# Will this change to a Trainium2 kernel pass its check?

The kernel runs 3 model parts in a row (bertb, ebf, cerebras) on the 8 cores of one Trainium2 chip. It is written with Tile and Bass and kept as a source tree under src/, which a build step joins into one file. The check builds it, runs it in the instruction-level simulator with the race detector on, and compares the outputs with a reference. The source before the change passes.

## The change

~~~diff
--- a/src/bertb/ffn.py
+++ b/src/bertb/ffn.py
@@ -68,7 +68,7 @@
         self.there["x1T", i] = (norms.turn0, norms.turn1)[i](k, y, self.there["normed", i])
         self.free[2] = self.there["x1T", i][0]
         if i:
-            pad(k, 4, 30)
+            pad(k, 4, 60)
             self.free |= dict.fromkeys((3, 4, 5), (k.s.att["ex"], ATT["ex"]))
             self.free[0] = self.there["normed", 1][1]
     def up(self, i, h):
@@ -112,11 +112,11 @@
             op = accumulate(k.nc, halves(k, i, DOWN[i])[b], [(t["hidT"][:, h, COLS[i]], part)], start=False, stop=h == 23)
         if h == 23 or (i == 0 and h % 6 == 5):
             y.up("pe", op)
-    def run(self, late_pads, following):
+    def run(self, late_pads, ebf):
         k, y, self.late_pads = self.k, self.y, late_pads
         for step, i, h in FLOW[3:]:
-            if step == "next":
-                following()
+            if step in ebf:
+                ebf[step]()
             elif step in ("project", "turn"):
                 getattr(self, step)(i)
             else:
--- a/src/bertb/plan.py
+++ b/src/bertb/plan.py
@@ -43,8 +43,8 @@
     return hid | A.table(arena, A.WORK, A.END, first + over_xs + ffn)
 PROJECT_AT = 23
 TURN_AT, UP_AT = 16, 20
-NEXT_AT = 18
-BESIDE = 12
+NEXT_AT, KEYS_AT = 13, 20
+BESIDE = 4
 def flow():
     out = [("vec", 1, 0), ("project", 1, 0), ("turn", 1, 0)]
     up0 = [("up", 0, h) for h in range(24)]
@@ -55,12 +55,12 @@
         if x >= UP_AT:
             out += up0[(x - UP_AT) * BESIDE // (48 - UP_AT) : (x - UP_AT + 1) * BESIDE // (48 - UP_AT)]
     for h in range(24):
-        out += [("next", 0, 0)] * (h == NEXT_AT) + up0[BESIDE + h : BESIDE + h + 1] + [("down", 0, h)]
+        out += [("next", 0, 0)] * (h == NEXT_AT) + [("keys", 0, 0)] * (h == KEYS_AT) + up0[BESIDE + h : BESIDE + h + 1] + [("down", 0, h)]
     return out
 def raises(step, tile, h):
     if step == "down":
         return int(h % 24 == 23 if tile else h % 6 == 5)
-    return {"vec": 3, "project": 1 + tile, "turn": 2, "next": 2, "up": 1}[step]
+    return {"vec": 3, "project": 1 + tile, "turn": 2, "next": 2, "keys": 8, "up": 1}[step]
 PE_PROJECT, PE_ATTEND, PE_VEC = 1, 18, 21
 FLOW, AFTER = flow(), {}
 PE_END = PE_VEC
--- a/src/cerebras/mlp.py
+++ b/src/cerebras/mlp.py
@@ -21,10 +21,10 @@
     norm.rstd(nc, s, dve + 1, stat, 128, base, EPS, t["par"])
     nc.vector.wait_ge(s.pool, pool + 1)
     rows, src = t["xhat4"][:, i, :].rearrange("p (r c) -> p r c", r=8), t["row_all"][:, :, i, 0:COLS]
-    nc.vector.tensor_scalar(rows[:, 0:4], src[:, 0:4], col(norm.MEAN), col(norm.RSTD), ALU.subtract, ALU.mult).then_inc(s.dve, 1)
+    nc.vector.tensor_scalar(rows[:, 0:5], src[:, 0:5], col(norm.MEAN), col(norm.RSTD), ALU.subtract, ALU.mult).then_inc(s.dve, 1)
     norm.shift_op(nc, s, pool + 1, stat, 128, base)
     nc.scalar.wait_ge(s.pool, pool + 2)
-    norm.normalize(nc, s, rows[:, 4:8], src[:, 4:8], stat, 128, base)
+    norm.normalize(nc, s, rows[:, 5:8], src[:, 5:8], stat, 128, base)
 def turn(k, n, i):
     nc, s, t = k.nc, k.s, k.t
     gain, bias = cols(t["vec"], column("cerebras_g_m"), 12), cols(t["vec"], column("cerebras_b_m"), 12)
--- a/src/ebf/norm_in.py
+++ b/src/ebf/norm_in.py
@@ -9,8 +9,8 @@
     norm.stats(nc, s, y.n.dve, halves(x), t["stat"], LOC, 16, EPS, t["par"])
     norm.apply(nc, s, y.n.dve + 4, y.n.pool + 1, t["xhat"][:], x, t["stat"], LOC, 16)
     y.add(dve=5, pool=1)
-    y.wait(nc.tensor, y.at("dve"), y.at("act"))
-    transpose.to_psum(nc, s, k.arena, t["xhat"], t["ident"], LOC, (0, 1))
+    y.wait(nc.tensor, y.at("dve"))
+    transpose.to_psum(nc, s, k.arena, t["xhat"], t["ident"], LOC, (6, 7))
     y.add(pe=2)
     nc.vector.wait_ge(s.pe, y.n.pe - 1)
     nc.scalar.wait_ge(s.pe, y.n.pe)
@@ -18,8 +18,8 @@
     for out, g, b in (("haT", "ebf_g_a", "ebf_b_a"), ("hgT", "ebf_g_g", "ebf_b_g")):
         outs = [t[out][:, c, :] for c in range(6)]
         gain, bias = cols(t["vec"], column(g), 6), cols(t["vec"], column(b), 6)
-        transpose.out_dve(nc, s, k.arena, outs, gain, bias, LOC, 0)
-        transpose.out_act(nc, s, k.arena, outs, gain, bias, LOC, 1)
+        transpose.out_dve(nc, s, k.arena, outs, gain, bias, LOC, 6)
+        transpose.out_act(nc, s, k.arena, outs, gain, bias, LOC, 7)
         y.add(dve=3, act=3)
         marks.append((y.at("dve"), y.at("act")))
     return marks
--- a/src/ebf/plan.py
+++ b/src/ebf/plan.py
@@ -10,8 +10,7 @@
         out += [("product", 2 * p - 2)] * (p > 0) + [("score", p + 1)] * (p < 5) + [("turn", 2 * p)]
         out += local[p : p + 1] + [("product", 2 * p - 1)] * (p > 0) + [("turn", 2 * p + 1)]
     return out + [("product", 10), ("product", 11)]
-PE_KEYS = before.PE_END
-PE_GATE = PE_KEYS + 8
+PE_GATE = before.PE_END
 PE_QUERIES = PE_GATE + 27
 PE_ATTEND = PE_QUERIES + 6
 ATTEND = attend_flow()
@@ -77,10 +76,10 @@
     part = lambda b, done, *own: Unit(f"ebf_in{b}", [128, 6, D], by_chunks(w("in", D * b, D * b + D), 3), PE_GATE + done, *own)
     values, attended = before.PE_VEC, before.AFTER["turn", 1, 0]
     out = [
-        Unit("ebf_k", [128, 6, D], by_chunks(w("k", 0, D), 3), PE_KEYS + 7),
+        Unit("ebf_k", [128, 6, D], by_chunks(w("k", 0, D), 3), before.AFTER["keys", 0, 0] - 2),
         part(2, 6, (A.WORK + 15392, values)),
         part(3, 12, (A.WORK + 24608, values)),
-        Unit("ebf_v", [128, 6, D], by_chunks(w("v", 0, D), 3), PE_GATE, (A.WORK + 4608, attended)),
+        Unit("ebf_v", [128, 6, D], by_chunks(w("v", 0, D), 3), before.AFTER["keys", 0, 0], (A.WORK + 4608, attended)),
         bias(0), part(0, 19), part(1, 26),
         Unit("ebf_q", [128, 6, D], by_chunks(w("q", 0, D), 3), PE_ATTEND),
         bias(1),
--- a/src/ebf/project.py
+++ b/src/ebf/project.py
@@ -4,10 +4,10 @@
 from src.common.vec import column
 from src.ebf.config import LOC, OWN, own
 from src.ebf.plan import B_V
-def keys_values(k, y, turned):
+def keys_values(k, y, turned, left):
     nc, s, t = k.nc, k.s, k.t
     stream.arrived(nc.tensor, s, k.u["ebf_k"])
-    y.wait(nc.tensor, *turned)
+    y.wait(nc.tensor, *turned, y.at("act"))
     keys = []
     for m in range(6):
         keys.append(key(k, y, m, keys[m - 2] if m >= 2 else None))
@@ -19,7 +19,7 @@
             y.wait(nc.tensor, y.up("dve", op))
     stream.arrived(nc.tensor, s, k.u["ebf_v"])
     nc.tensor.wait_ge(s.first["row1"], 48)
-    y.wait(nc.tensor, y.at("pool"))
+    y.wait(nc.tensor, y.at("pool"), *left)
     return keys[4:], [value(k, y, b) for b in range(2)]
 def key(k, y, m, free):
     nc, t = k.nc, k.t
--- a/src/schedule.py
+++ b/src/schedule.py
@@ -79,12 +79,15 @@
     stream.load(nc, s, units[2:upto])
     nc.sync.wait_ge(s.keys, exchange.ARRIVED)
     stream.load(nc, s, units[upto:])
-    marks = []
-    def following():
+    turned = []
+    def norms_of_tile1():
         y.n = taps.select(k, norms.norm_m1(k, y.n, [bertb_plan.AFTER["down", 1, x] for x in (23, 47)]))
-        marks.extend(norm_in.emit(k, y))
-    flow.run(x1_pads, following)
-    return y, marks
+        turned.extend(norm_in.emit(k, y))
+    def keys():
+        ebf_project.send(k, y, *ebf_project.keys_values(k, y, *turned))
+        turned.append(y.n.dve)
+    flow.run(x1_pads, {"next": norms_of_tile1, "keys": keys})
+    return y, turned[-1]
 def early_loads(k, pid):
     early = [u for u in k.u.values() if not u.after]
     step = lambda lo, hi: stream.load(k.nc, k.s, early[lo:hi])
@@ -101,10 +104,7 @@
     step(8, 10)
     k.nc.sync.wait_ge(k.s.rx["mix0a"], 16)
     step(10, 11)
-def ebf(k, y, normed, pid):
-    keys, values = ebf_project.keys_values(k, y, normed[0])
-    ready = y.n.dve
-    ebf_project.send(k, y, keys, values)
+def ebf(k, y, ready, pid):
     n = y.n
     n = norms.norm_m0(k, n, bertb_plan.PE_END)
     normed = n.dve
~~~

## Review

Which banks do halves and the pad at line 71 of src/bertb/ffn.py touch, and what do the free marks order?

~~~text
$ cat -n src/bertb/ffn.py | sed -n '1,80p'
1	from src.bertb import norms
2	from src.bertb.config import LOC, WIDE
3	from src.bertb.plan import AFTER, ATT, B_DOWN, B_O, FLOW, PE_END
4	from src.common import hidden, stream, vec
5	from src.common.mm import accumulate, cols, pad, pair
6	from src.common.types import ACT
7	from src.common.vec import column
8	from src.ebf import taps
9	COLS = (slice(0, 64), slice(64, WIDE))
10	TOKENS = (slice(0, 64), slice(64, LOC))
11	PROJECT, UP, DOWN = (1, 0), ((3, 5, 0, 2), (3, 4, 5, 0)), (4, 6)
12	EARLY = 6
13	def halves(k, i, bank):
14	    if i:
15	        return [pair(k.arena, bank, 128)[:, b] for b in range(2)]
16	    return [k.arena.bank(bank, 64, 384, row0=64 * b) for b in range(2)]
17	def pads(k, y):
18	    y.wait(k.nc.gpsimd, y.at("pool"))
19	    for name in ("recv", "hidT"):
20	        y.up("pool", k.nc.gpsimd.memset(k.t[name][:, :, LOC:], 0.0))
21	def late_pads(k, y):
22	    y.wait(k.nc.gpsimd, (k.s.pe, AFTER["turn", 1, 0]))
23	    return [y.up("pool", k.nc.gpsimd.memset(ap, 0.0)) for ap in (k.t["x1T"][:, :, LOC:], k.t["rows1"][:])]
24	class Flow:
25	    def __init__(self, k, y, pads):
26	        self.k, self.y, self.pads, self.free, self.there, self.bias = k, y, pads, {}, {}, cols(k.t["vec"], column("bertb_b_up"), 24)
27	    def beside(self):
28	        k, y = self.k, self.y
29	        out = {35: [self.vec], 37: [lambda: self.residual(1)], 42: [lambda: self.project(1)]}
30	        for c in range(EARLY):
31	            out.setdefault(36 + c, []).append(lambda c=c: taps.gate(k, y, c, c + 1))
32	        return out
33	    def vec(self):
34	        k, y = self.k, self.y
35	        k.nc.tensor.wait_ge(k.s.att["mx"], ATT["mx"])
36	        y.n = vec.transpose(k.nc, k.s, y.n, k.arena, k.t["vec_rows"], k.t["ident"], k.t["vec"], 2)
37	        self.free[2] = y.at("dve")
38	        taps.query_bias(k, y)
39	    def residual(self, i):
40	        k, t = self.k, self.k.t
41	        k.nc.tensor.wait_ge(k.s.first["own"], 64)
42	        k.nc.tensor.wait_ge(k.s.first["rows0"], 32)
43	        rows, m = ((64, 64), (120, 128))[i]
44	        for b, ps in enumerate(halves(k, i, PROJECT[i])):
45	            accumulate(k.nc, ps, [(t["ident"][0:rows, 0:m], t["own"][0:rows, i, 384 * b : 384 * b + 384])], stop=False)
46	        for b, ps in enumerate(halves(k, i, PROJECT[i])):
47	            accumulate(k.nc, ps, [(t["ones"][:, 0:m], t["rows0"][:, B_O + 384 * b : B_O + 384 * b + 384])], start=False, stop=False)
48	    def project(self, i):
49	        k, y, t = self.k, self.y, self.k.t
50	        wo = [k.u[f"bertb_wo{h}"] for h in range(2)]
51	        if i:
52	            for w in wo:
53	                stream.arrived(k.nc.tensor, k.s, w)
54	            y.wait(k.nc.tensor, self.pads)
55	        else:
56	            self.residual(0)
57	        for sem in (("mix0b", "mix0c"), ("mix0a",))[i]:
58	            k.nc.tensor.wait_ge(k.s.rx[sem], 16)
59	        marks, ps = [], halves(k, i, PROJECT[i])
60	        for r, b in [(r, b) for b in range(2) for r in range(8)] if i else [(r, b) for r in range(8) for b in range(2)]:
61	            w = wo[r % 2].tensor[:, r // 2, 384 * b : 384 * b + 384]
62	            op = accumulate(k.nc, ps[b], [(t["recv"][:, r, COLS[i]], w)], start=False, stop=r == 7)
63	            if r == 7 and (i or b):
64	                marks.append(y.up("pe", op))
65	        self.there["normed", i] = norms.norm_a1(k, y, marks) if i else norms.norm_a0(k, y)
66	    def turn(self, i):
67	        k, y = self.k, self.y
68	        self.there["x1T", i] = (norms.turn0, norms.turn1)[i](k, y, self.there["normed", i])
69	        self.free[2] = self.there["x1T", i][0]
70	        if i:
71	            pad(k, 4, 30)
72	            self.free |= dict.fromkeys((3, 4, 5), (k.s.att["ex"], ATT["ex"]))
73	            self.free[0] = self.there["normed", 1][1]
74	    def up(self, i, h):
75	        k, y, t = self.k, self.y, self.k.t
76	        w = k.u[f"bertb_up{h // 6}"]
77	        if h == 0:
78	            y.wait(k.nc.tensor, *self.there["x1T", i])
79	        if i and h % 6 == 0:
80	            stream.arrived(k.nc.tensor, k.s, w)
~~~

pad(k, 4, n) at line 71 runs right after turn1, DOWN[0] is 4, and halves for tile 0 uses one bank. Line 72 marks banks 3, 4 and 5 free on att ex. What do up and down wait on, and which banks do they use?

~~~text
$ cat -n src/bertb/ffn.py | sed -n '74,140p'
74	    def up(self, i, h):
75	        k, y, t = self.k, self.y, self.k.t
76	        w = k.u[f"bertb_up{h // 6}"]
77	        if h == 0:
78	            y.wait(k.nc.tensor, *self.there["x1T", i])
79	        if i and h % 6 == 0:
80	            stream.arrived(k.nc.tensor, k.s, w)
81	        bank = UP[i][h % 4]
82	        ps = k.arena.bank(bank, 128, (64, 120)[i])
83	        weights = lambda c: w.tensor[:, c, 128 * (h % 6) : 128 * (h % 6) + 128]
84	        pairs = [(weights(c), t["x1T"][:, c, TOKENS[i]]) for c in range(6)]
85	        hidden.chunk(k, ps, pairs, self.free[bank], y.n.pe + 1, t["hidT"][:, h, TOKENS[i]], ACT.Gelu_apprx_tanh, self.bias[h])
86	        y.add(pe=1, act=1)
87	        self.free[bank] = self.there["hid", i, h] = y.at("act")
88	    def down_bias(self, i):
89	        k, t = self.k, self.k.t
90	        m = (64, 128)[i]
91	        if i:
92	            k.nc.tensor.wait_ge(k.s.att["mv"], ATT["mv"])
93	            self.y.wait(k.nc.tensor, self.late_pads)
94	        else:
95	            self.y.wait(k.nc.tensor, self.free[DOWN[0]])
96	        for b, ps in enumerate(halves(k, i, DOWN[i])):
97	            accumulate(k.nc, ps, [(t["ones"][:, 0:m], t["rows0"][:, B_DOWN + 384 * b : B_DOWN + 384 * b + 384])], stop=False)
98	        for c in range(3):
99	            for b, ps in enumerate(halves(k, i, DOWN[i])):
100	                accumulate(k.nc, ps[:, 128 * c : 128 * c + 128], [(t["x1T"][:, 3 * b + c, COLS[i]], t["ident"][:])], start=False, stop=False)
101	    def down(self, i, h):
102	        k, y, t = self.k, self.y, self.k.t
103	        if h == 0:
104	            self.down_bias(i)
105	        each, h = ([h // 24] if i else [0, 1]), h % 24
106	        w = k.u[f"bertb_down{h // 6}"]
107	        if each == [0] and h % 6 == 0:
108	            stream.arrived(k.nc.tensor, k.s, w)
109	        y.wait(k.nc.tensor, self.there["hid", i, h])
110	        for b in each:
111	            part = w.tensor[:, h % 6, 384 * b : 384 * b + 384]
112	            op = accumulate(k.nc, halves(k, i, DOWN[i])[b], [(t["hidT"][:, h, COLS[i]], part)], start=False, stop=h == 23)
113	        if h == 23 or (i == 0 and h % 6 == 5):
114	            y.up("pe", op)
115	    def run(self, late_pads, following):
116	        k, y, self.late_pads = self.k, self.y, late_pads
117	        for step, i, h in FLOW[3:]:
118	            if step == "next":
119	                following()
120	            elif step in ("project", "turn"):
121	                getattr(self, step)(i)
122	            else:
123	                getattr(self, step)(i, h)
124	            if (step, i, h) == ("up", 1, 12):
125	                taps.gate(k, y, EARLY, 12)
126	        assert y.n.pe == PE_END
~~~

halves is defined at lines 13 to 16 of src/bertb/ffn.py, and pad is called at line 71. What does src/bertb/plan.py place in memory, and how does it count the tensor engine's increments?

~~~text
$ cat -n src/bertb/plan.py | sed -n '1,80p'
1	from concourse import bass
2	from src.bertb.config import D, HALF, LOC, SEG0, T, WIDE
3	from src.common import arena as A
4	from src.common.stream import Unit, by_chunks
5	from src.common.types import BF16, F32
6	PAD = T + 8
7	def tensors(arena):
8	    first = [
9	        ("xs", [128, 10, D], BF16, 0),
10	        ("xT", [128, 6, PAD], BF16, 15360),
11	        ("wkqv", [128, 3, 6, 192], BF16, 30816),
12	        ("ka", [128, T], BF16, 42336),
13	        ("kb", [128, T], BF16, 44896),
14	        ("qa", [128, T], BF16, 47456),
15	        ("qbn", [64, PAD], BF16, 50016),
16	        ("qb", [128, 8 * HALF], BF16, 52608),
17	        ("vab", [128, 10, 2, 128], BF16, 54080),
18	        ("recv", [128, 8, WIDE], BF16, 59200),
19	        ("rows0", [128, 2112], BF16, 62272),
20	        ("own", [120, 2, D], BF16, 67136),
21	        ("gm_bm", [120, 2, D], BF16, 70208),
22	        ("pm", [128, 12], F32, 73280),
23	        ("bkq", [128, 3], F32, 73376),
24	        ("y0a", [128, 384], BF16, 73568),
25	        ("y0b", [120, D], BF16, 75104),
26	    ]
27	    over_xs = [
28	        ("pt", [128, 4, 512], BF16, 0),
29	        ("mixa", [64, PAD - SEG0 + 4], BF16, 4096),
30	        ("send", [128, 8, LOC], BF16, 6688),
31	        ("rinv", [64, 512], F32, 9632),
32	        ("nm", [128, 8, 128], BF16, 11712),
33	    ]
34	    ffn = [
35	        ("zhat1", [120, D], BF16, 13824),
36	        ("gm_bm0", [128, 2, 384], BF16, 33856),
37	        ("x1T", [128, 6, WIDE], BF16, 55616),
38	        ("tmp1", [120, D], F32, 57920),
39	        ("tmp0", [128, 384], F32, 62752),
40	        ("zhat0", [128, 384], BF16, 67136),
41	    ]
42	    hid = A.table(arena, A.DIAG, A.WORK, [("hidT", [128, 24, WIDE], BF16, 21504)])
43	    return hid | A.table(arena, A.WORK, A.END, first + over_xs + ffn)
44	PROJECT_AT = 23
45	TURN_AT, UP_AT = 16, 20
46	NEXT_AT = 18
47	BESIDE = 12
48	def flow():
49	    out = [("vec", 1, 0), ("project", 1, 0), ("turn", 1, 0)]
50	    up0 = [("up", 0, h) for h in range(24)]
51	    for h in range(24):
52	        out += [("project", 0, 0)] * (h == PROJECT_AT) + [("up", 1, h)]
53	    for x in range(48):
54	        out += [("turn", 0, 0)] * (x == TURN_AT) + [("down", 1, x)]
55	        if x >= UP_AT:
56	            out += up0[(x - UP_AT) * BESIDE // (48 - UP_AT) : (x - UP_AT + 1) * BESIDE // (48 - UP_AT)]
57	    for h in range(24):
58	        out += [("next", 0, 0)] * (h == NEXT_AT) + up0[BESIDE + h : BESIDE + h + 1] + [("down", 0, h)]
59	    return out
60	def raises(step, tile, h):
61	    if step == "down":
62	        return int(h % 24 == 23 if tile else h % 6 == 5)
63	    return {"vec": 3, "project": 1 + tile, "turn": 2, "next": 2, "up": 1}[step]
64	PE_PROJECT, PE_ATTEND, PE_VEC = 1, 18, 21
65	FLOW, AFTER = flow(), {}
66	PE_END = PE_VEC
67	for item in FLOW:
68	    PE_END += raises(*item)
69	    AFTER[item] = PE_END
70	ATT = {"sc": 48, "mx": 48, "nm": 16, "rw": 16, "rc": 5, "st": 50, "ex": 50, "av": 50, "mv": 5}
71	B_KQV, B_O, B_DOWN = 0, 576, 1344
72	def units(ins):
73	    wo, up, down = ins["bertb_w_o"], ins["bertb_w_up"], ins["bertb_w_down"]
74	    lo, hi = slice(0, 64), slice(64, 128)
75	    out = []
76	    for h in range(2):
77	        a = bass.AP(wo, 128 * h * D, [[D, 64], [192 * D, 4], [1, D]])
78	        b = bass.AP(wo, 64 * D, [[D, 64], [192 * D, 4], [1, D]])
79	        out.append(Unit(f"bertb_wo{h}", [128, 4, D], [(lo, a), (hi, b)], AFTER["project", 0, 0]))
80	    for b in range(4):
~~~

The diff changes the bank and the waits of norm_in. What does src/ebf/norm_in.py write and read in full, and with which waits?

~~~text
$ cat -n src/ebf/norm_in.py | sed -n '1,40p'
1	from src.common import norm, transpose
2	from src.common.mm import cols, halves
3	from src.common.vec import column
4	from src.ebf.config import EPS, LOC
5	def emit(k, y):
6	    nc, s, t = k.nc, k.s, k.t
7	    x = t["y0b"][:]
8	    y.wait(nc.vector, y.at("dve"))
9	    norm.stats(nc, s, y.n.dve, halves(x), t["stat"], LOC, 16, EPS, t["par"])
10	    norm.apply(nc, s, y.n.dve + 4, y.n.pool + 1, t["xhat"][:], x, t["stat"], LOC, 16)
11	    y.add(dve=5, pool=1)
12	    y.wait(nc.tensor, y.at("dve"), y.at("act"))
13	    transpose.to_psum(nc, s, k.arena, t["xhat"], t["ident"], LOC, (0, 1))
14	    y.add(pe=2)
15	    nc.vector.wait_ge(s.pe, y.n.pe - 1)
16	    nc.scalar.wait_ge(s.pe, y.n.pe)
17	    marks = []
18	    for out, g, b in (("haT", "ebf_g_a", "ebf_b_a"), ("hgT", "ebf_g_g", "ebf_b_g")):
19	        outs = [t[out][:, c, :] for c in range(6)]
20	        gain, bias = cols(t["vec"], column(g), 6), cols(t["vec"], column(b), 6)
21	        transpose.out_dve(nc, s, k.arena, outs, gain, bias, LOC, 0)
22	        transpose.out_act(nc, s, k.arena, outs, gain, bias, LOC, 1)
23	        y.add(dve=3, act=3)
24	        marks.append((y.at("dve"), y.at("act")))
25	    return marks
~~~

The diff moves keys_values into the flow. Which banks and tiles do keys_values, key, value and send use in src/ebf/project.py, and with which waits?

~~~text
$ cat -n src/ebf/project.py | sed -n '1,80p'
1	from src.common import exchange, stream
2	from src.common.mm import accumulate, cols, pair
3	from src.common.types import ACT, ALU
4	from src.common.vec import column
5	from src.ebf.config import LOC, OWN, own
6	from src.ebf.plan import B_V
7	def keys_values(k, y, turned):
8	    nc, s, t = k.nc, k.s, k.t
9	    stream.arrived(nc.tensor, s, k.u["ebf_k"])
10	    y.wait(nc.tensor, *turned)
11	    keys = []
12	    for m in range(6):
13	        keys.append(key(k, y, m, keys[m - 2] if m >= 2 else None))
14	        if m == 0:
15	            y.wait(nc.vector, *turned)
16	            for g in range(3):
17	                src = t["haT"][:, :, 40 * g + 4 : 40 * g + 36].rearrange("p c (i a) -> p c a i", a=2)
18	                op = nc.vector.tensor_copy(t["ha_own"][:, :, 32 * g : 32 * g + 32].rearrange("p c (a i) -> p c a i", a=2), src)
19	            y.wait(nc.tensor, y.up("dve", op))
20	    stream.arrived(nc.tensor, s, k.u["ebf_v"])
21	    nc.tensor.wait_ge(s.first["row1"], 48)
22	    y.wait(nc.tensor, y.at("pool"))
23	    return keys[4:], [value(k, y, b) for b in range(2)]
24	def key(k, y, m, free):
25	    nc, t = k.nc, k.t
26	    bias = cols(t["vec"], column("ebf_b_k"), 6)[m]
27	    ps, w, dst = k.arena.bank(2 + m % 2, 128, OWN), k.u["ebf_k"].tensor, t["key_own"][:, m, :]
28	    there = y.up("pe", accumulate(nc, ps, [(w[:, c, 128 * m : 128 * m + 128], own(t["haT"][:, c, :])) for c in range(6)], after=free))
29	    y.wait(nc.scalar if m % 2 else nc.vector, there)
30	    if m % 2:
31	        return y.up("act", nc.scalar.activation(out=dst, in_=ps, func=ACT.Identity, bias=bias))
32	    return y.up("dve", nc.vector.tensor_scalar(dst, ps, bias, None, ALU.add))
33	def value(k, y, b):
34	    nc, t = k.nc, k.t
35	    ps, part = pair(k.arena, 6, 128)[:, b], slice(384 * b, 384 * b + 384)
36	    accumulate(nc, ps, [(t["ones"][:, 0:128], t["rows1"][:, B_V + 384 * b : B_V + 384 * b + 384])], stop=False)
37	    there = y.up("pe", accumulate(nc, ps, [(t["ha_own"][:, c, :], k.u["ebf_v"].tensor[:, c, part]) for c in range(6)], start=False))
38	    dst, src = t["value_own"][:, part], pair(k.arena, 6, OWN)[:, b]
39	    y.wait(nc.scalar if b else nc.vector, there)
40	    return y.up("act", nc.scalar.copy(dst, src)) if b else y.up("dve", nc.vector.tensor_copy(dst, src))
41	def send(k, y, keys, values):
42	    nc, t = k.nc, k.t
43	    nc.gpsimd.wait_ge(k.s.tx, 48)
44	    exchange.granted(k, "kv_free")
45	    y.wait(nc.gpsimd, *keys)
46	    to, mine = t["key_all"][:].rearrange("p r m q -> p r (m q)"), t["key_own"][:].rearrange("p m q -> p (m q)")
47	    exchange.gather(k, to, mine, "key", "R p f -> S p R f", k.s.keys)
48	    y.wait(nc.gpsimd, *values)
49	    exchange.gather(k, t["value_all"][:], t["value_own"][:], "val", "R (g i) f -> S (R i) g f", g=6)
50	def queries(k, n):
51	    nc, s, t = k.nc, k.s, k.t
52	    w = k.u["ebf_q"]
53	    stream.arrived(nc.tensor, s, w)
54	    bias = cols(t["vec"], column("ebf_b_q"), 6)
55	    for m in range(6):
56	        ps, free = k.arena.bank(6 + m % 2, 128, LOC), (s.act, n.act + m - 1) if m >= 2 else None
57	        accumulate(nc, ps, [(w.tensor[:, c, 128 * m : 128 * m + 128], t["haT"][:, c, :]) for c in range(6)], after=free).then_inc(s.pe, 1)
58	        nc.scalar.wait_ge(s.pe, n.pe + m + 1)
59	        nc.scalar.activation(out=t["qT"][:, m, 0:LOC], in_=ps[:, ::-1], func=ACT.Identity, bias=bias[m], scale=0.125).then_inc(s.act, 1)
60	    return n._replace(pe=n.pe + 6, act=n.act + 6)
~~~

The diff changes unit release counts and PE_GATE in src/ebf/plan.py. Which units and offsets does that file set, and which counts free them?

~~~text
$ cat -n src/ebf/plan.py | sed -n '1,80p'
1	from concourse import bass
2	from src.bertb import plan as before
3	from src.common import arena as A
4	from src.common.stream import Unit, by_chunks
5	from src.common.types import BF16, F32
6	from src.ebf.config import D, LOC, MID, OWN
7	def attend_flow():
8	    out, local = [("score", 0), ("taps", 0)], [("taps", 1), ("taps", 2), ("project", 0), ("project", 1)]
9	    for p in range(6):
10	        out += [("product", 2 * p - 2)] * (p > 0) + [("score", p + 1)] * (p < 5) + [("turn", 2 * p)]
11	        out += local[p : p + 1] + [("product", 2 * p - 1)] * (p > 0) + [("turn", 2 * p + 1)]
12	    return out + [("product", 10), ("product", 11)]
13	PE_KEYS = before.PE_END
14	PE_GATE = PE_KEYS + 8
15	PE_QUERIES = PE_GATE + 27
16	PE_ATTEND = PE_QUERIES + 6
17	ATTEND = attend_flow()
18	AFTER = {step: PE_ATTEND + i + 1 for i, step in enumerate(ATTEND)}
19	PE_PROJECT = PE_ATTEND + len(ATTEND)
20	PE_MERGE = PE_PROJECT + 8
21	PE_NORM_M = PE_MERGE + 5
22	PE_UP = PE_NORM_M + 2
23	PE_DOWN = PE_UP + 13
24	PE_HAND = PE_DOWN + 2
25	PE_END = PE_HAND + 1
26	B_V, B_MERGE, B_DOWN = 0, 768, 1536
27	PB = 1552
28	def tensors(arena):
29	    diagonals = A.table(arena, A.DIAG, A.WORK, [("dg7", [128, 12, 7, 128], BF16, 0), ("dg3", [128, 12, 3, 128], BF16, 21504)])
30	    return diagonals | A.table(
31	        arena, A.WORK, A.END,
32	        [
33	            ("rows1", [128, 2304], BF16, 0),
34	            ("mixn", [128, D], BF16, 4608),
35	            ("mixT1", [128, 6, LOC], BF16, 6144),
36	            ("aT", [128, 12, LOC], BF16, 9632),
37	            ("uT", [128, 12, LOC], BF16, 12512),
38	            ("cT", [128, 12, LOC], BF16, 15392),
39	            ("sq", [128, 12, LOC], BF16, 18272),
40	            ("mean_g", [128, LOC], F32, 21152),
41	            ("var_g", [LOC, 2], F32, 21632),
42	            ("diag_g", [LOC, LOC], F32, 27840),
43	            ("gated", [128, 12, MID], BF16, 22112),
44	            ("pairT", [128, 12, MID], BF16, 24576),
45	            ("mT", [128, 12, 128], BF16, 15392),
46	            ("ones_f", [128, 128], F32, 74592),
47	            ("prob", [128, 2, D], BF16, 29344),
48	            ("probT", [128, 2, 6, 128], BF16, 32416),
49	            ("key_all", [128, 8, 6, OWN], BF16, 35648),
50	            ("value_all", [128, 6, D], BF16, 44864),
51	            ("xhat", [LOC, D], BF16, 54080),
52	            ("haT", [128, 6, LOC], BF16, 55616),
53	            ("hgT", [128, 6, LOC], BF16, 57056),
54	            ("key_own", [128, 6, OWN], BF16, 58496),
55	            ("value_own", [OWN, D], BF16, 59648),
56	            ("qT", [128, 6, 128], BF16, 61184),
57	            ("x2", [OWN, D], BF16, 65792),
58	            ("xhat2", [OWN, D], BF16, 67328),
59	            ("h2T", [128, 6, OWN], BF16, 68864),
60	            ("hid1T", [128, 12, 128], BF16, 18464),
61	            ("y1", [OWN, D], BF16, 61184),
62	            ("hand_all", [128, 2, D], BF16, 62720),
63	            ("max_sum", [LOC, 24], F32, 28320),
64	            ("biased", [LOC, 2, D], F32, 62720),
65	            ("sel", [LOC, 128], BF16, 74336),
66	            ("ha_own", [128, 6, 128], BF16, 68672),
67	            ("xhat3", [32, D], BF16, 54080),
68	        ],
69	    )
70	def units(ins, pbpad, pid):
71	    w = lambda name, c0, c1: ins[f"ebf_w_{name}"][:, c0:c1].rearrange("(k p) n -> p k n", p=128)
72	    rows = lambda name, r0, r1: ins[f"ebf_w_{name}"][r0:r1, :].rearrange("(k p) n -> p k n", p=128)
73	    def bias(b):
74	        window = lambda q, r, n: bass.AP(pbpad, pid * -32 + (224 + 256 * q + r + 6 * b * PB), [[1, n], [PB, 6], [1, D]])
75	        parts = [(slice(40 * q + r, 40 * q + r + n), window(q, r, n)) for q in range(3) for r, n in ((0, 32), (32, 8))]
76	        return Unit(f"ebf_bias{b}", [LOC, 6, D], parts, AFTER[(("score", 3), ("turn", 11))[b]])
77	    part = lambda b, done, *own: Unit(f"ebf_in{b}", [128, 6, D], by_chunks(w("in", D * b, D * b + D), 3), PE_GATE + done, *own)
78	    values, attended = before.PE_VEC, before.AFTER["turn", 1, 0]
79	    out = [
80	        Unit("ebf_k", [128, 6, D], by_chunks(w("k", 0, D), 3), PE_KEYS + 7),
~~~

x1T, [128, 6, WIDE] at 55616, and haT at 55616 in src/ebf/plan.py start at one address; the hazards are (a) haT and hgT over x1T, now that "next" at h 13 precedes up0 17 to 23, (b) banks 6 and 7, (c) the weight release counts, (d) the placements of rows1 and key_own. What is WIDE?

~~~text
$ grep -rnE 'WIDE|LOC =|LOC, |def table|def bank|overlap|claim|live' src
src/ebf/config.py:5:LOC = 3 * WIN
src/ebf/norm_in.py:9:    norm.stats(nc, s, y.n.dve, halves(x), t["stat"], LOC, 16, EPS, t["par"])
src/ebf/norm_in.py:10:    norm.apply(nc, s, y.n.dve + 4, y.n.pool + 1, t["xhat"][:], x, t["stat"], LOC, 16)
src/ebf/norm_in.py:13:    transpose.to_psum(nc, s, k.arena, t["xhat"], t["ident"], LOC, (0, 1))
src/ebf/norm_in.py:21:        transpose.out_dve(nc, s, k.arena, outs, gain, bias, LOC, 0)
src/ebf/norm_in.py:22:        transpose.out_act(nc, s, k.arena, outs, gain, bias, LOC, 1)
src/ebf/project.py:5:from src.ebf.config import LOC, OWN, own
src/ebf/merge.py:6:from src.ebf.config import LOC, MID, OWN, near
src/ebf/merge.py:16:        op = nc.tensor.transpose(k.arena.bank16(c // 3, 128, LOC, LOC * (c % 3)), t["mixn"][0:LOC, 128 * c : 128 * c + 128], t["flip"][0:LOC, 0:LOC])
src/ebf/gate.py:47:    var = k.arena.bank(5, LOC, 1)
src/ebf/gate.py:52:    nc.gpsimd.tensor_tensor(t["var_g"][:, 1:2], t["var_g"][:, 0:1], t["par"][0:LOC, 4:5], ALU.pow).then_inc(s.pool, 1)
src/ebf/gate.py:54:    nc.vector.tensor_scalar(t["diag_g"][:], t["ident"][0:LOC, 0:LOC], t["var_g"][:, 1:2], None, ALU.mult).then_inc(s.dve, 1)
src/ebf/gate.py:59:    y.wait(nc.vector, y.up("pe", accumulate(nc, rstd, [(t["ones_f"][0:LOC, :], t["diag_g"][:])])))
src/ebf/plan.py:6:from src.ebf.config import D, LOC, MID, OWN
src/ebf/plan.py:41:            ("var_g", [LOC, 2], F32, 21632),
src/ebf/plan.py:42:            ("diag_g", [LOC, LOC], F32, 27840),
src/ebf/plan.py:51:            ("xhat", [LOC, D], BF16, 54080),
src/ebf/plan.py:63:            ("max_sum", [LOC, 24], F32, 28320),
src/ebf/plan.py:64:            ("biased", [LOC, 2, D], F32, 62720),
src/ebf/plan.py:65:            ("sel", [LOC, 128], BF16, 74336),
src/ebf/plan.py:76:        return Unit(f"ebf_bias{b}", [LOC, 6, D], parts, AFTER[(("score", 3), ("turn", 11))[b]])
src/ebf/taps.py:3:from src.ebf.config import LOC, OWN, own
src/ebf/taps.py:21:    k.nc.gpsimd.tensor_copy(k.t["sel"][:, 0:OWN].rearrange("p (g q) -> p g q", g=3), own(k.t["ident"][0:LOC, 0:LOC])).then_inc(k.s.pool, 1)
src/ebf/attend.py:38:        self.done["exp", h] = y.up("act", softmax.exponential_of_negated(k.nc, t["prob"][0:LOC, h % 2, :], t["biased"][:, h % 2, :], neg, total))
src/ebf/attend.py:111:        mix = k.arena.bank(6, LOC, 768).rearrange("p (h e) -> p h e", h=HEADS)
src/ebf/attend.py:112:        each = sums.unsqueeze(2).broadcast_to([LOC, HEADS, HEAD])
src/ebf/attend.py:113:        y.up("dve", k.nc.vector.tensor_tensor(t["mixn"][0:LOC, :].rearrange("p (h e) -> p h e", h=HEADS), mix, each, ALU.mult))
src/common/arena.py:21:    def bank(self, b, rows, cols, lo=0, row0=0):
src/common/arena.py:23:    def bank16(self, b, rows, cols, lo=0):
src/common/arena.py:25:def table(arena, base, limit, rows):
src/bertb/mix.py:1:from src.bertb.config import LOC, SEG0
src/bertb/config.py:11:LOC = 64 + SEGS * WIN
src/bertb/config.py:13:WIDE = 64 + 128
src/bertb/plan.py:2:from src.bertb.config import D, HALF, LOC, SEG0, T, WIDE
src/bertb/plan.py:18:        ("recv", [128, 8, WIDE], BF16, 59200),
src/bertb/plan.py:37:        ("x1T", [128, 6, WIDE], BF16, 55616),
src/bertb/plan.py:42:    hid = A.table(arena, A.DIAG, A.WORK, [("hidT", [128, 24, WIDE], BF16, 21504)])
src/bertb/ffn.py:2:from src.bertb.config import LOC, WIDE
src/bertb/ffn.py:9:COLS = (slice(0, 64), slice(64, WIDE))
~~~

The arena places tiles through A.table. How does src/common/arena.py turn an offset into a tensor, and does it record an owner of the bytes?

~~~text
$ cat -n src/common/arena.py | sed -n '1,80p'
1	from src.common.types import BF16, F32, U8
2	BASE = 16512
3	SLOT = 9216
4	N_SLOT = 11
5	CONST = BASE + N_SLOT * SLOT
6	CONST_BYTES = 4096
7	DIAG = CONST + CONST_BYTES
8	DIAG_BYTES = 30720
9	WORK = DIAG + DIAG_BYTES
10	END = 229344
11	BANK = 512
12	class Arena:
13	    def __init__(self, nc, stack):
14	        self.nc = nc
15	        stack.enter_context(nc.sbuf_tensor("slab", [128, END - BASE], U8))
16	        self.psum = nc.alloc_psum_tensor("psum", [128, 8 * BANK], F32)
17	        self.psum16 = self.psum[:].bitcast(BF16)
18	    def place(self, name, shape, dtype, offset):
19	        assert BASE <= offset and offset % 32 == 0, (name, offset)
20	        return self.nc.alloc_sbuf_tensor_at(name, shape, dtype, offset=offset)
21	    def bank(self, b, rows, cols, lo=0, row0=0):
22	        return self.psum[row0 : row0 + rows, b * BANK + lo : b * BANK + lo + cols]
23	    def bank16(self, b, rows, cols, lo=0):
24	        return self.psum16[0:rows, 2 * b * BANK + lo : 2 * b * BANK + lo + cols]
25	def table(arena, base, limit, rows):
26	    out = {}
27	    for name, shape, dtype, offset in rows:
28	        size = 4 if dtype == F32 else 2
29	        for n in shape[1:]:
30	            size *= n
31	        assert base + offset + size <= limit, (name, base + offset + size, limit)
32	        out[name] = arena.place(name, shape, dtype, base + offset)
33	    return out
~~~

The arena asserts the limits and the alignment of a tile and compares no tile with another, so its asserts let overlaps through: x1T spans 55616 to 57920 and haT 55616 to 57056. up0 17 to 23 read x1T after "next". norm_in writes haT through out_dve and out_act. What do to_psum, out_dve and out_act wait on in src/common/transpose.py?

~~~text
$ cat -n src/common/transpose.py | sed -n '1,60p'
1	from src.common.types import ACT, ALU
2	def to_psum(nc, s, arena, x, ident, m, banks):
3	    for k in range(6):
4	        op = nc.tensor.transpose(arena.bank16(banks[k // 3], 128, m, m * (k % 3)), x[0:m, 128 * k : 128 * k + 128], ident[0:m, 0:m])
5	        if k % 3 == 2:
6	            op.then_inc(s.pe, 1)
7	def out_dve(nc, s, arena, outs, gain, bias, m, bank):
8	    for k in range(3):
9	        nc.vector.tensor_scalar(outs[k], arena.bank16(bank, 128, m, m * k), gain[k], bias[k], ALU.mult, ALU.add).then_inc(s.dve, 1)
10	def out_act(nc, s, arena, outs, gain, bias, m, bank):
11	    for k in range(3, 6):
12	        nc.scalar.activation(out=outs[k], in_=arena.bank16(bank, 128, m, m * (k - 3)), func=ACT.Identity, bias=bias[k], scale=gain[k]).then_inc(s.act, 1)
~~~

The hidden chunk of up waits on a bank mark. What does hidden.chunk in src/common/hidden.py make the tensor engine wait for?

~~~text
$ cat -n src/common/hidden.py | sed -n '1,40p'
1	from src.common.mm import accumulate
2	def chunk(k, ps, pairs, free, pe, out, func, bias):
3	    nc, s = k.nc, k.s
4	    accumulate(nc, ps, pairs, after=free).then_inc(s.pe, 1)
5	    nc.scalar.wait_ge(s.pe, pe)
6	    nc.scalar.activation(out=out, in_=ps, func=func, bias=bias).then_inc(s.act, 1)
~~~

Banks 6 and 7 belong to DOWN[1] and norm_m1 reads them before norm_in transposes into them. The diff removes the wait of the tensor engine on act in norm_in. Which engines read banks 6 and 7 in norm_m1, and what orders them before the transposes of norm_in?

~~~text
$ cat -n src/bertb/norms.py | sed -n '41,100p'
41	        out = t["x1T"][:, c, 64:184]
42	        if c < 4:
43	            y.up("dve", nc.vector.tensor_scalar(out, src(c), gain[c], bias[c], ALU.mult, ALU.add))
44	        else:
45	            y.up("act", nc.scalar.activation(out=out, in_=src(c), func=ACT.Identity, bias=bias[c], scale=gain[c]))
46	    return y.at("dve"), y.at("act")
47	def norm_a0(k, y):
48	    x0 = k.arena.bank(1, 128, 384)
49	    y.wait(k.nc.vector, y.at("pe"))
50	    stats0(k, y.n, x0, True)
51	    y.add(dve=5, pool=2)
52	    y.wait(k.nc.scalar, y.at("dve"))
53	    norm.normalize(k.nc, k.s, k.t["zhat0"][:], x0, k.t["stat"], 128, 0)
54	    y.add(act=1)
55	    return y.at("act")
56	def turn0(k, y, normed):
57	    nc, t = k.nc, k.t
58	    gain, bias = cols(t["vec"], column("bertb_g_a"), 6), cols(t["vec"], column("bertb_b_a"), 6)
59	    src = lambda c, lo, n: k.arena.bank16((2, 2, 1)[c], 128, n, 128 * (c % 2) + lo)
60	    y.wait(nc.tensor, normed)
61	    for c in range(3):
62	        op = nc.tensor.transpose(src(c, 0, 128), t["zhat0"][:, 128 * c : 128 * c + 128], t["ident"][:])
63	        if c:
64	            y.wait(nc.vector if c == 1 else nc.scalar, y.up("pe", op))
65	    for c in range(3):
66	        for half in range(2):
67	            chunk = c + 3 * half
68	            out, ps = t["x1T"][:, chunk, 0:64], src(c, 64 * half, 64)
69	            if c < 2:
70	                y.up("dve", nc.vector.tensor_scalar(out, ps, gain[chunk], bias[chunk], ALU.mult, ALU.add))
71	            else:
72	                y.up("act", nc.scalar.activation(out=out, in_=ps, func=ACT.Identity, bias=bias[chunk], scale=gain[chunk]))
73	    return y.at("dve"), y.at("act")
74	def norm_m1(k, n, pe):
75	    nc, s, t = k.nc, k.s, k.t
76	    ps = pair(k.arena, 6, 120)
77	    nc.vector.wait_ge(s.first["bcast"], 32)
78	    norm.stats(nc, s, n.dve, ps, t["stat"], 120, 16, EPS, k.t["par"], [(s.pe, x) for x in pe])
79	    nc.vector.wait_ge(s.dve, n.dve + 4)
80	    scale(k, n._replace(dve=n.dve + 4, pool=n.pool + 1), halves(t["tmp1"][:]), ps, halves(t["gm_bm"][:, 0, :]), t["stat"][0:120, 16:32])
81	    nc.vector.scalar_tensor_tensor(
82	        t["y0b"][:], t["tmp1"][:], t["stat"][0:120, 16 + norm.RSTD : 17 + norm.RSTD], t["gm_bm"][:, 1, :], ALU.mult, ALU.add
83	    ).then_inc(s.dve, 1)
84	    return n._replace(dve=n.dve + 6, pool=n.pool + 1)
85	def norm_m0(k, n, pe):
86	    nc, s, t = k.nc, k.s, k.t
87	    ps = k.arena.bank(4, 128, 384)
88	    nc.vector.wait_ge(s.first["bcast0"], 64)
89	    nc.vector.wait_ge(s.pe, pe)
90	    stats0(k, n, ps, False)
91	    nc.vector.wait_ge(s.dve, n.dve + 5)
92	    scale(k, n._replace(dve=n.dve + 5, pool=n.pool + 1), t["tmp0"][:], ps, t["gm_bm0"][:, 0, :], t["stat"][:, 0:16])
93	    rstd = t["stat"][:, norm.RSTD : norm.RSTD + 1]
94	    nc.vector.scalar_tensor_tensor(t["y0a"][:], t["tmp0"][:], rstd, t["gm_bm0"][:, 1, :], ALU.mult, ALU.add).then_inc(s.dve, 1)
95	    return n._replace(dve=n.dve + 7, pool=n.pool + 1)
96	def scale(k, n, tmp, ps, gain, stat):
97	    nc, s = k.nc, k.s
98	    nc.vector.scalar_tensor_tensor(tmp, ps, stat[:, norm.MEAN : norm.MEAN + 1], gain, ALU.subtract, ALU.mult).then_inc(s.dve, 1)
99	    nc.vector.wait_ge(s.dve, n.dve + 1)
100	    nc.vector.wait_ge(s.pool, n.pool)
~~~

The bodies of norm.stats and norm.apply decide what the tensor engine sees before transposing. Which engines and marks do they use in src/common/norm.py?

~~~text
$ cat -n src/common/norm.py | sed -n '1,70p'
1	from src.common.types import ACT, ALU
2	MEAN, VAR, RSTD, SHIFT = 12, 13, 14, 15
3	REGION = 16
4	def stats(nc, s, dve, x, stat, m, base, eps, par, there=()):
5	    st = stat[0:m, base : base + 12].rearrange("p (a b) -> p a b", a=2)
6	    for i in range(2):
7	        if there:
8	            nc.vector.wait_ge(*there[i])
9	        nc.vector.bn_stats(out=st[:, i, :], in_=x[:, i, :]).then_inc(s.dve, 1)
10	    nc.vector.wait_ge(s.dve, dve + 2)
11	    nc.vector.bn_aggr(out=stat[0:m, base + MEAN : base + VAR + 1], in_=st).then_inc(s.dve, 1)
12	    rstd(nc, s, dve + 3, stat, m, base, eps, par)
13	def rstd(nc, s, dve, stat, m, base, eps, par):
14	    col = lambda c: stat[0:m, base + c : base + c + 1]
15	    nc.vector.wait_ge(s.dve, dve)
16	    nc.vector.tensor_scalar(col(VAR), col(VAR), eps, None, ALU.add).then_inc(s.dve, 1)
17	    nc.gpsimd.wait_ge(s.dve, dve + 1)
18	    nc.gpsimd.tensor_tensor(col(RSTD), col(VAR), par[0:m, 4:5], ALU.pow).then_inc(s.pool, 1)
19	def shift_op(nc, s, pool, stat, m, base):
20	    col = lambda c: stat[0:m, base + c : base + c + 1]
21	    nc.gpsimd.wait_ge(s.pool, pool)
22	    nc.gpsimd.tensor_scalar(col(SHIFT), col(MEAN), col(RSTD), -1.0, ALU.mult, ALU.mult).then_inc(s.pool, 1)
23	def apply(nc, s, dve, pool, out, x, stat, m, base):
24	    col = lambda c: stat[0:m, base + c : base + c + 1]
25	    nc.vector.wait_ge(s.dve, dve)
26	    nc.vector.wait_ge(s.pool, pool)
27	    nc.vector.tensor_scalar(out, x, col(MEAN), col(RSTD), ALU.subtract, ALU.mult).then_inc(s.dve, 1)
28	def normalize(nc, s, out, x, stat, m, base):
29	    col = lambda c: stat[0:m, base + c : base + c + 1]
30	    nc.scalar.activation(out=out, in_=x, func=ACT.Identity, bias=col(SHIFT), scale=col(RSTD)).then_inc(s.act, 1)
~~~

norms.py shows the vector engine as reader of banks 6 and 7 in norm_m1, ahead of y0b and xhat.

## Verdict

1. The change sets BESIDE to 4 and NEXT_AT to 13. In flow() the last loop emits up0[4 + h] before down 0 h, after "next" at h 13, so the ups of tile 0 with h 17 to 23 now follow norm_in. Before, BESIDE 12 put the last up at h 11, ahead of "next" at 18.
2. x1T lies at A.WORK + 55616 and takes 6 * 192 * 2 = 2304 bytes, to 57920 (bertb/plan.py 37). haT starts at 55616 and hgT at 57056 (ebf/plan.py 52, 53). table() and place() do not compare tiles with each other. Bytes 55616 to 55744 hold x1T chunk 0 of tile 0 and lie in haT chunk 0.
3. norm_in lines 15 to 22 make the vector and scalar engines wait for the transposes, not for ups 17 to 23. Up 17 reads x1T (ffn.py 84) and waits for a bank mark of up 13, on act, older than norm_in. Nothing orders it with the vector engine's writes of haT. This weighs most: it should fire as a race, and later ups would also read haT values.
4. Banks 6 and 7: the vector engine reads them in norm_m1 (norms.py 76 to 80), then makes xhat; the tensor engine waits for that dve mark. This hazard is closed.
5. Keys at h 20 follow the last up at h 19 and wait on act for banks 2 and 3. This is closed for the ups.
6. Open, likely harmless: the mlp.py split, the sends, the later release counts.

Forecast: data race.

## The check

~~~text
tile_stack_bertb_ebf_cerebras.py: 49 modules, 2329 lines
E   concourse.bass_interp.WorkerRaceCondition: Worker process crashed during simulation: 1 (exit code 1), 2 (exit code 1), 3 (exit code 1), 4 (exit code 1), 8 (exit code 1)
E   Worker 1 raised bass_rust.RaceCondition: Single-core race (core 0)
E   WRITE(timed_kernel/haT_154) without proper synchronization with prior op READ(timed_kernel/x1T_129) which is PE instruction #793, but this WRITE is only synchronized with PE instructions through #789.
E   Prior Instruction I-2036 :  PE Matmult wait:S[act]>=66 out=[dt.float32@psum_set+2560:[[4096, 128], [1, 64]]] in=[dt.bfloat16@timed_kernel/x1T_129_set:[[1152, 128], [1, 64]], dt.bfloat16@timed_kernel/bertb_up2_220_set+640:[[4608, 128], [1, 128]]] start_tensor_calc=True stop_tensor_calc=False tile_size=(128, 128) tile_position=(0, 0)  layer=timed_kernel
E   Current Instruction I-2024 : DVE TensorScalarPtr wait:S[pe]>=77 out=[dt.bfloat16@timed_kernel/haT_154_set:[[720, 128], [1, 120]]] in=[dt.bfloat16@psum_set+6144:[[8192, 128], [1, 120]], dt.float32@timed_kernel/vec_97_set+24:[[384, 128], [1, 1]], dt.float32@timed_kernel/vec_97_set+30:[[384, 128], [1, 1]]] op0=AluOpType.mult reverse0=False op1=AluOpType.add reverse1=False apply_transpose=False is_tensor_scalar_addr=False is_scalar_tensor_tensor=False is_tensor_tensor_scan=False negate_second_output=False  update:S[dve]++1 layer=timed_kernel
E   Prior READ AP: PhysicalAccessPattern(ap=[[1152, 128], [1, 64]], offset=0, dtype=dt.bfloat16, dynamic_ap_info=None, memref='timed_kernel/x1T_129', memsetref='timed_kernel/x1T_129_set', shape_register=None, bass_ap=None)
E   Current WRITE AP: PhysicalAccessPattern(ap=[[720, 128], [1, 120]], offset=0, dtype=dt.bfloat16, dynamic_ap_info=None, memref='timed_kernel/haT_154', memsetref='timed_kernel/haT_154_set', shape_register=None, bass_ap=None)
E   Shadow view of prior READ:992
E   Shadow view of current WRITE:1104
E   Prior Instruction Traceback:
E     File "test_sim_stack_bertb_ebf_cerebras.py", line 1161, in test_tile_stack_bertb_ebf_cerebras
E       _rtest()
E     File "test_sim_stack_bertb_ebf_cerebras.py", line 867, in test_tile_stack_bertb_ebf_cerebras
E       _ret = tile_stack_bertb_ebf_cerebras_kernel(tc, ins, outs)
E     File "src/main.py:15, in tile_stack_bertb_ebf_cerebras_kernel
E       schedule__run(tc, ins, outs)
E     File "src/schedule.py:40, in schedule__run
E       n = schedule__ebf(k, *schedule__bertb(k, pid), pid)
E     File "src/schedule.py:89, in schedule__bertb
E       flow.run(x1_pads, {"next": norms_of_tile1, "keys": keys})
E     File "src/bertb/ffn.py:123, in run
E       getattr(self, step)(i, h)
E     File "src/bertb/ffn.py:85, in up
E       common_hidden__chunk(k, ps, pairs, self.free[bank], y.n.pe + 1, t["hidT"][:, h, bertb_ffn__TOKENS[i]], common_types__ACT.Gelu_apprx_tanh, self.bias[h])
E     File "src/common/hidden.py:4, in common_hidden__chunk
E       common_mm__accumulate(nc, ps, pairs, after=free).then_inc(s.pe, 1)
E     File "src/common/mm.py:3, in common_mm__accumulate
E       op = nc.tensor.matmul(out, lhsT, rhs, start=start and i == 0, stop=stop and i == len(pairs) - 1)
E   Current Instruction Traceback:
E     File "test_sim_stack_bertb_ebf_cerebras.py", line 1161, in test_tile_stack_bertb_ebf_cerebras
E       _rtest()
E     File "test_sim_stack_bertb_ebf_cerebras.py", line 867, in test_tile_stack_bertb_ebf_cerebras
E       _ret = tile_stack_bertb_ebf_cerebras_kernel(tc, ins, outs)
E     File "src/main.py:15, in tile_stack_bertb_ebf_cerebras_kernel
E       schedule__run(tc, ins, outs)
E     File "src/schedule.py:40, in schedule__run
E       n = schedule__ebf(k, *schedule__bertb(k, pid), pid)
E     File "src/schedule.py:89, in schedule__bertb
E       flow.run(x1_pads, {"next": norms_of_tile1, "keys": keys})
E     File "src/bertb/ffn.py:119, in run
...
E     File "src/common/transpose.py:9, in common_transpose__out_dve
E       nc.vector.tensor_scalar(outs[k], arena.bank16(bank, 128, m, m * k), gain[k], bias[k], common_types__ALU.mult, common_types__ALU.add).then_inc(s.dve, 1)
E   caused by RuntimeError: in instruction I-2024: OpDebugInfo(OpDebugInfoData { op_name: None, tensorizer_id: None, filename: Some("tile_stack_bertb_ebf_cerebras.py"), lineno: Some(1968), bass_funcname: Some("common_transpose__out_dve"), kernel_name: Some("test_tile_stack_bertb_ebf_cerebras:timed_kernel"), 
E   (The other workers' errors are in this exception's `raised`, and on stderr.)
1 failed
~~~

## Finding the cause

The check answered with a race: the vector engine's write of haT is unordered with the read of x1T by a matmul into bank 5. The gate follows the keys and takes ready. Which banks does src/ebf/gate.py use first, and on which marks does the tensor engine wait there?

~~~text
$ cat -n src/ebf/gate.py | sed -n '1,65p'
1	from src.common import hidden, stream
2	from src.common.mm import accumulate, cols
3	from src.common.types import ACT, ALU
4	from src.common.vec import column
5	from src.ebf.config import CH, EPS, LOC
6	ORDER = tuple(range(12, 24)) + tuple(range(12))
7	SUM_AT, VAR_AT = 13, 20
8	def up(k, n, ready, bank4):
9	    nc, s, t = k.nc, k.s, k.t
10	    bias = cols(t["vec"], column("ebf_b_in"), 24)
11	    for i, h in enumerate(ORDER):
12	        if i == SUM_AT:
13	            sum_channels(k, n, bank4)
14	            center(k, n)
15	        if i == VAR_AT:
16	            variance(k, n)
17	        w = k.u[f"ebf_in{h // 6}"]
18	        if h % 6 == 0:
19	            stream.arrived(nc.tensor, s, w)
20	        if i < 4:
21	            nc.tensor.wait_ge(s.dve, ready)
22	            nc.tensor.wait_ge(s.act, n.act)
23	        ps, free = k.arena.bank(i % 4, 128, LOC), (s.act, n.act + i - 3) if i >= 4 else None
24	        weights = lambda c: w.tensor[:, c, 128 * (h % 6) : 128 * (h % 6) + 128]
25	        dst = t["uT"][:, h - 12, :] if h >= 12 else t["aT"][:, h, :]
26	        pairs, pe = [(weights(c), t["hgT"][:, c, :]) for c in range(6)], n.pe + i + 1 + (i >= SUM_AT) + (i >= VAR_AT)
27	        hidden.chunk(k, ps, pairs, free, pe, dst, ACT.Gelu_apprx_tanh, bias[h])
28	    return n._replace(pe=n.pe + 26, act=n.act + 24, dve=n.dve + 5, pool=n.pool + 1)
29	def sum_channels(k, n, bank4):
30	    k.nc.tensor.wait_ge(k.s.act, n.act + 12)
31	    k.nc.tensor.wait_ge(k.s.dve, bank4)
32	    ones = k.t["ones"][:, 0:128]
33	    accumulate(k.nc, k.arena.bank(4, 128, LOC), [(ones, k.t["uT"][:, c, :]) for c in range(12)]).then_inc(k.s.pe, 1)
34	def everywhere(stat):
35	    return stat.unsqueeze(1).broadcast_to([128, 12, LOC])
36	def center(k, n):
37	    nc, s, t = k.nc, k.s, k.t
38	    nc.vector.wait_ge(s.pe, n.pe + SUM_AT + 1)
39	    nc.vector.tensor_scalar(t["mean_g"][:], k.arena.bank(4, 128, LOC), 1.0 / CH, None, ALU.mult).then_inc(s.dve, 1)
40	    nc.vector.wait_ge(s.dve, n.dve + 1)
41	    nc.vector.tensor_tensor(t["cT"][:], t["uT"][:], everywhere(t["mean_g"][:]), ALU.subtract).then_inc(s.dve, 1)
42	    nc.vector.wait_ge(s.dve, n.dve + 2)
43	    nc.vector.tensor_tensor(t["sq"][:], t["cT"][:], t["cT"][:], ALU.mult).then_inc(s.dve, 1)
44	def variance(k, n):
45	    nc, s, t = k.nc, k.s, k.t
46	    nc.tensor.wait_ge(s.dve, n.dve + 3)
47	    var = k.arena.bank(5, LOC, 1)
48	    accumulate(nc, var, [(t["sq"][:, c, :], t["ones"][:, 0:1]) for c in range(12)]).then_inc(s.pe, 1)
49	    nc.vector.wait_ge(s.pe, n.pe + VAR_AT + 2)
50	    nc.vector.tensor_scalar(t["var_g"][:, 0:1], var, 1.0 / CH, EPS, ALU.mult, ALU.add).then_inc(s.dve, 1)
51	    nc.gpsimd.wait_ge(s.dve, n.dve + 4)
52	    nc.gpsimd.tensor_tensor(t["var_g"][:, 1:2], t["var_g"][:, 0:1], t["par"][0:LOC, 4:5], ALU.pow).then_inc(s.pool, 1)
53	    nc.vector.wait_ge(s.pool, n.pool + 1)
54	    nc.vector.tensor_scalar(t["diag_g"][:], t["ident"][0:LOC, 0:LOC], t["var_g"][:, 1:2], None, ALU.mult).then_inc(s.dve, 1)
55	def scale(k, y):
56	    nc, t = k.nc, k.t
57	    y.wait(nc.tensor, y.at("dve"))
58	    rstd = k.arena.bank(4, 128, LOC)
59	    y.wait(nc.vector, y.up("pe", accumulate(nc, rstd, [(t["ones_f"][0:LOC, :], t["diag_g"][:])])))
60	    return y.up("dve", nc.vector.tensor_tensor(t["cT"][:], t["cT"][:], everywhere(rstd), ALU.mult))
61	def gains(k, y, scaled):
62	    nc, t = k.nc, k.t
63	    gain, bias = cols(t["vec"], column("ebf_g_s"), 12), cols(t["vec"], column("ebf_b_s"), 12)
64	    for engine in (nc.vector, nc.gpsimd, nc.scalar):
65	        y.wait(engine, scaled)
~~~

The split of rows in mlp.py was left open in the verdict. On which marks do the transposes of rows 0 to 7 wait in src/cerebras/mlp.py?

~~~text
$ cat -n src/cerebras/mlp.py | sed -n '1,60p'
1	from src.cerebras.config import COLS, EPS
2	from src.cerebras.plan import B_DOWN
3	from src.common import exchange, hidden, norm, stream
4	from src.common.mm import accumulate, cols, warm
5	from src.common.types import ACT, ALU, F32
6	from src.common.vec import column
7	TURN = ((0, 5), (6, 7))
8	UP = (1, 2, 3)
9	DOWN = (4, 0, 5, 4)
10	ON_DVE = 7
11	PE = {"turn": (0, 8), "up": (2, 14), "down": (10, 20)}
12	ACT_AT = {"norm": (0, 6), "turn": (1, 13), "up": (7, 20), "down": (18, 26)}
13	DVE = {"norm": (0, 10), "turn": (3, 13), "down": (20, 22)}
14	END = {"pe": 24, "act": 28, "dve": 24, "pool": 4}
15	def normed(k, n, i):
16	    nc, s, t = k.nc, k.s, k.t
17	    stat, base, dve, pool = t["stat"], 16 * i, n.dve + DVE["norm"][i], n.pool + 2 * i
18	    col = lambda c: stat[:, base + c : base + c + 1]
19	    nc.vector.wait_ge(s.rx["row2" + "ab"[i]], 16)
20	    nc.vector.bn_aggr(out=stat[:, base + norm.MEAN : base + norm.VAR + 1], in_=t["row_all"][:, :, i, COLS:].bitcast(F32)).then_inc(s.dve, 1)
21	    norm.rstd(nc, s, dve + 1, stat, 128, base, EPS, t["par"])
22	    nc.vector.wait_ge(s.pool, pool + 1)
23	    rows, src = t["xhat4"][:, i, :].rearrange("p (r c) -> p r c", r=8), t["row_all"][:, :, i, 0:COLS]
24	    nc.vector.tensor_scalar(rows[:, 0:5], src[:, 0:5], col(norm.MEAN), col(norm.RSTD), ALU.subtract, ALU.mult).then_inc(s.dve, 1)
25	    norm.shift_op(nc, s, pool + 1, stat, 128, base)
26	    nc.scalar.wait_ge(s.pool, pool + 2)
27	    norm.normalize(nc, s, rows[:, 5:8], src[:, 5:8], stat, 128, base)
28	def turn(k, n, i):
29	    nc, s, t = k.nc, k.s, k.t
30	    gain, bias = cols(t["vec"], column("cerebras_g_m"), 12), cols(t["vec"], column("cerebras_b_m"), 12)
31	    pe = n.pe + PE["turn"][i]
32	    src = lambda c: k.arena.bank16(TURN[i][c >= ON_DVE], 128, 128, 128 * (c - ON_DVE if c >= ON_DVE else c))
33	    nc.tensor.wait_ge(s.dve, n.dve + DVE["norm"][i] + 3)
34	    nc.tensor.wait_ge(s.act, n.act + ACT_AT["norm"][i] + 1)
35	    for c in range(12):
36	        op = nc.tensor.transpose(src(c), t["xhat4"][:, i, 128 * c : 128 * c + 128], t["ident"][:])
37	        if c in (ON_DVE - 1, 11):
38	            op.then_inc(s.pe, 1)
39	    nc.vector.wait_ge(s.pe, pe + 1)
40	    nc.scalar.wait_ge(s.pe, pe + 2)
41	    for c in range(12):
42	        dst = t["h4T"][:, c, 128 * i : 128 * i + 128]
43	        if c < ON_DVE:
44	            nc.vector.tensor_scalar(dst, src(c), gain[c], bias[c], ALU.mult, ALU.add).then_inc(s.dve, 1)
45	        else:
46	            nc.scalar.activation(out=dst, in_=src(c), func=ACT.Identity, bias=bias[c], scale=gain[c]).then_inc(s.act, 1)
47	def up(k, n, i):
48	    nc, s, t = k.nc, k.s, k.t
49	    bias = cols(t["vec"], column("cerebras_b_up"), 6)
50	    pe, act = n.pe + PE["up"][i], n.act + ACT_AT["up"][i]
51	    nc.tensor.wait_ge(s.dve, n.dve + DVE["turn"][i] + ON_DVE)
52	    nc.tensor.wait_ge(s.act, n.act + ACT_AT["turn"][i] + 12 - ON_DVE)
53	    for b in range(2):
54	        stream.arrived(nc.tensor, s, k.u[f"cerebras_up{b}"])
55	    rows = slice(128 * i, 128 * i + 128)
56	    for h in range(6):
57	        w = lambda c: k.u[f"cerebras_up{c // 6}"].tensor[:, c % 6, 128 * h : 128 * h + 128]
58	        pairs, free = [(w(c), t["h4T"][:, c, rows]) for c in range(12)], (s.act, act + h - 2) if h >= 3 else None
59	        hidden.chunk(k, k.arena.bank(UP[h % 3], 128, 128), pairs, free, pe + h + 1, t["hid4T"][:, h, rows], ACT.Gelu_apprx_tanh, bias[h])
60	def down(k, n, i):
~~~

The order to try leaves no reader of x1T behind "next". How does the changed flow() in src/bertb/plan.py place the ups, and how do BESIDE and NEXT_AT fix the last one?

~~~text
$ cat -n src/bertb/plan.py | sed -n '44,70p'
44	PROJECT_AT = 23
45	TURN_AT, UP_AT = 16, 20
46	NEXT_AT, KEYS_AT = 13, 20
47	BESIDE = 4
48	def flow():
49	    out = [("vec", 1, 0), ("project", 1, 0), ("turn", 1, 0)]
50	    up0 = [("up", 0, h) for h in range(24)]
51	    for h in range(24):
52	        out += [("project", 0, 0)] * (h == PROJECT_AT) + [("up", 1, h)]
53	    for x in range(48):
54	        out += [("turn", 0, 0)] * (x == TURN_AT) + [("down", 1, x)]
55	        if x >= UP_AT:
56	            out += up0[(x - UP_AT) * BESIDE // (48 - UP_AT) : (x - UP_AT + 1) * BESIDE // (48 - UP_AT)]
57	    for h in range(24):
58	        out += [("next", 0, 0)] * (h == NEXT_AT) + [("keys", 0, 0)] * (h == KEYS_AT) + up0[BESIDE + h : BESIDE + h + 1] + [("down", 0, h)]
59	    return out
60	def raises(step, tile, h):
61	    if step == "down":
62	        return int(h % 24 == 23 if tile else h % 6 == 5)
63	    return {"vec": 3, "project": 1 + tile, "turn": 2, "next": 2, "keys": 8, "up": 1}[step]
64	PE_PROJECT, PE_ATTEND, PE_VEC = 1, 18, 21
65	FLOW, AFTER = flow(), {}
66	PE_END = PE_VEC
67	for item in FLOW:
68	    PE_END += raises(*item)
69	    AFTER[item] = PE_END
70	ATT = {"sc": 48, "mx": 48, "nm": 16, "rw": 16, "rc": 5, "st": 50, "ex": 50, "av": 50, "mv": 5}
~~~

In mlp.py the transposes wait for both halves at lines 33 and 34, and the gate waits on ready and on act at lines 21 and 22. flow() emits up0[BESIDE + h] at h, so the last up falls at h = 23 - BESIDE. Does the check pass once the last up precedes "next"?

The message names the vector engine's write of haT, transpose.py line 9, against the tensor engine's read of x1T called from ffn.py line 85, into psum from float32 element 2560 on, the bank 5 of up 0 17. The write waits for pe 77, the mark of the first three transposes of norm_in. haT and x1T both start at A.WORK + 55616, so a reader of x1T issued behind those transposes is not covered by that wait. The last loop of flow() emits up0[BESIDE + h] ahead of down 0 h, so the last up falls at h = 23 - BESIDE. The change set BESIDE to 4, which gives 19, and NEXT_AT to 13, so ups 17 to 23 come behind the transposes and nothing orders them with the write. BESIDE 12 gives 11, ahead of 13.

~~~diff
--- a/src/bertb/plan.py
+++ b/src/bertb/plan.py
@@ -44,7 +44,7 @@
 PROJECT_AT = 23
 TURN_AT, UP_AT = 16, 20
 NEXT_AT, KEYS_AT = 13, 20
-BESIDE = 4
+BESIDE = 12
 def flow():
     out = [("vec", 1, 0), ("project", 1, 0), ("turn", 1, 0)]
     up0 = [("up", 0, h) for h in range(24)]
~~~

The kernel likely passes: the 24 ups of tile 0 end at h 11, "next" stays at h 13 and the keys at h 20, so the wait of the vector engine on the transposes covers the reads of x1T. The earlier keys phase remains the part least proven.

~~~text
tile_stack_bertb_ebf_cerebras.py: 49 modules, 2329 lines
Relative error of output 0 in the simulator: 3.541e-03
Relative error of output 1 in the simulator: 5.659e-03
Relative error of output 2 in the simulator: 6.470e-03
1 passed
~~~

## Why

In src/bertb/plan.py the change set BESIDE to 4 and NEXT_AT to 13, so ups 17 to 23 of tile 0 followed "next". Those ups read x1T, and norm_in in src/ebf/norm_in.py writes haT, which starts at the same offset, 55616. The vector engine's write of haT waited for pe 77, the mark of the first three transposes of norm_in, which covered no matmul of up 17. The check raised RaceCondition: the write was synchronized with PE instructions through 789, and the read of x1T was 793. With BESIDE back at 12 and the rest of the change kept, the check passed, which bears this out. In these runs, sharing bytes between x1T and haT held where the last up of tile 0 stood ahead of "next" in flow(), and failed where seven ups stood behind it.

Read before the verdict: src/bertb/ffn.py:1-80, src/bertb/ffn.py:74-140, src/bertb/plan.py:1-80, src/ebf/norm_in.py:1-40, src/ebf/project.py:1-80, src/ebf/plan.py:1-80, src/common/arena.py:1-80, src/common/transpose.py:1-60, src/common/hidden.py:1-40, src/bertb/norms.py:41-100, src/common/norm.py:1-70.
